# Will this change to a Trainium2 kernel pass its check?

The kernel runs 3 model parts in a row (ast, sdxl, stablelm) on the 8 cores of one Trainium2 chip. It is written with Tile and Bass and kept as a source tree under src/, which a build step joins into one file. The check builds it, runs it in the instruction-level simulator with the race detector on, and compares the outputs with a reference. The source before the change passes.

## The change

~~~diff
--- a/src/ast/attention.py
+++ b/src/ast/attention.py
@@ -20,18 +20,19 @@
     with Section(env, f"a{i}_attention") as s:
         banks = Banks(env)
         made, columns = {}, [slice(j * PART, (j + 1) * PART) for j in range(3)]
-        jobs = [Job(weight, columns[j], 2 + 2 * j, lambda token, j=j: made.update({j: token})) for j in range(3)]
+        jobs = [Job(weight, columns[j], bank, lambda token, j=j: made.update({j: token})) for j, bank in enumerate((4, 6, 2))]
         products.run(s, banks, source.group, jobs, products.halves(cfg.COLS))
         env.stream.signal()
-        keys = [qkv.key(s, banks, 2, rows, slot, made[0], cols.col("b_k", i, rows)) for slot, rows in enumerate((LOW, HIGH))]
-        queries = [qkv.query(s, banks, 4, rows, unit, half, made[1], cols.col("b_q", i, rows)) for unit, rows, half in ((0, LOW, 0), (1, LOW, 1), (2, HIGH, None))]
-        banks.release(2, 2, *keys)
-        banks.release(4, 2, *queries)
+        keys = [qkv.key(s, banks, 4, rows, slot, made[0], cols.col("b_k", i, rows)) for slot, rows in enumerate((LOW, HIGH))]
+        queries = [qkv.query(s, banks, 6, rows, unit, half, made[1], cols.col("b_q", i, rows)) for unit, rows, half in ((0, LOW, 0), (1, LOW, 1), (2, HIGH, None))]
+        banks.release(4, 2, *keys)
+        banks.release(6, 2, *queries)
         units = [Unit(u, slot, outs[u], (queries[u],), (keys[slot],), ()) for u, slot in enumerate((0, 0, 1))]
         s.finish_all(made[2], weight, *source.every)
         work = Attention(s, banks, units)
-        work.ahead(0, *range(6))
-        ready = qkv.value(s, banks, 6, PART, slice(0, 2), made[2], env.tile("vt0"), cols.col("b_v", i))
+        work.ahead(0, 0)
+        ready = qkv.value(s, banks, 2, PART, slice(0, 2), made[2], env.tile("vt0"), 7, cols.col("b_v", i))
+        work.ahead(0, 1, 2)
         for unit in units:
             unit.ready_v = ready
         work.run()
--- a/src/common/qkv.py
+++ b/src/common/qkv.py
@@ -17,18 +17,18 @@
     if bias is None:
         return s.do("dve", env.nc.vector.tensor_scalar_mul, out, src, SCALE, needs=(made,))
     return s.do("dve", env.nc.vector.tensor_scalar, out=out, in0=src, scalar1=bias, scalar2=SCALE, op0=ALU.add, op1=ALU.mult, needs=(made,))
-def value(s, banks, bank, rows, slots, made, vt, bias=None):
-    env, blocks = s.env, TOKENS // PART
-    half = blocks // 2
+def value(s, banks, bank, rows, slots, made, vt, spare, bias=None):
+    env, half = s.env, TOKENS // PART // 2
     flat = evacuate(s, wide(vt[:rows, :]), pair(banks, bank, slice(0, rows)), bias, made)
+    banks.release(bank, 2, flat)
+    out = banks.flat(spare)[:, : half * rows].rearrange("p (b n) -> p b n", n=rows)
     tokens = []
     for i in (0, 1):
-        out = banks.flat(bank + i)[:, : half * rows].rearrange("p (b n) -> p b n", n=rows)
         for b in range(half):
             at = (i * half + b) * PART
-            turned = s.matmul(out[:, b, :], vt[:rows, at : at + PART], env.tile("ident")[:rows, :rows], needs=(flat,), mark=b == half - 1)
+            turned = s.matmul(out[:, b, :], vt[:rows, at : at + PART], env.tile("ident")[:rows, :rows], needs=(flat, *banks.needs(spare)), mark=b == half - 1)
         dst = env.tile("v")[:, i * half : (i + 1) * half, slots, :HEAD]
         tokens.append(s.do("act", env.nc.scalar.copy, dst, out.rearrange("p b (n e) -> p b n e", e=HEAD), needs=(turned,)))
-        banks.release(bank + i, 1, tokens[-1])
+        banks.release(spare, 1, tokens[-1])
     return tokens
 
--- a/src/common/units.py
+++ b/src/common/units.py
@@ -10,7 +10,6 @@
         for b in (
             Buffer(f"weights{i}", [PART, BLOCKS, UNIT], BF16, first, last),
             Buffer(f"rinv{i}", [HEAD, UNIT], F32, first, last),
-            Buffer(f"peaks{i}", [PART, CUTS, 2], F32, first, last),
             Buffer(f"neg{i}", [PART, 8], BF16, first, last),
         )
     ]
@@ -23,26 +22,25 @@
         self.row, self.weighed, self.summed, self.mixed = {}, {}, {}, {}
     def work(self, name, i):
         return self.env.tile(f"{name}{i % BUFS}")
-    def score(self, i, t):
-        s, u, half, bank = self.s, self.units[i], TOKENS // 2, t % 2
-        (b, h), out = divmod(t, 2), self.banks.flat(bank)[:, :half]
-        q, k = self.env.tile("q")[:, u.unit, b * PART : (b + 1) * PART], self.env.tile("k")[:, u.slot, h * half : (h + 1) * half]
-        made = s.matmul(out, q, k, needs=(*u.ready_q, *u.ready_k, *self.banks.needs(bank)), mark=True)
-        self.peak = s.do("dve", self.env.nc.vector.tensor_reduce, out=self.work("peaks", i)[:, b, h : h + 1], in_=out, axis=AXIS.X, op=ALU.max, needs=(made,))
-        self.banks.release(bank, 1, self.peak)
-    def combine(self, i):
-        out, peaks = self.work("neg", i)[:, :CUTS], self.work("peaks", i)[:]
-        self.least = self.s.do("dve", self.env.nc.vector.tensor_reduce, out=out, in_=peaks, axis=AXIS.X, op=ALU.max, negate=True, needs=(self.peak,))
+    def score(self, i, b):
+        s, u, half, bank = self.s, self.units[i], TOKENS // 2, (CUTS * i + b) % 2 * 2
+        q, k, out = self.env.tile("q")[:, u.unit, b * PART : (b + 1) * PART], self.env.tile("k")[:, u.slot, :], self.banks.view(bank, 2)[:, :, :half]
+        needs = (*u.ready_q, *u.ready_k, *self.banks.needs(bank, 2))
+        for h in (0, 1):
+            made = s.matmul(out[:, h, :], q, k[:, h * half : (h + 1) * half], needs=needs, mark=h == 1)
+        least = self.work("neg", i)[:, b : b + 1]
+        self.least = s.do("dve", self.env.nc.vector.tensor_reduce, out=least, in_=out, axis=AXIS.XY, op=ALU.max, negate=True, needs=(made,))
+        self.banks.release(bank, 2, self.least)
     def turn(self, i):
-        s, env, bank = self.s, self.env, 6 + i % 2
+        s, env, bank = self.s, self.env, 7
         neg, row = self.work("neg", i), self.banks.flat(bank)[:1, :UNIT]
         needs = (self.least, *self.banks.needs(bank))
         for b in range(CUTS):
             turned = s.matmul(row[:, b * PART : (b + 1) * PART], neg[:, b : b + 1], env.tile("ident")[:], needs=needs, mark=b == CUTS - 1)
-        self.row[i] = s.do("act", env.nc.scalar.copy, env.tile("q")[HEAD : HEAD + 1, self.units[i].unit, :], row, needs=(turned,))
+        self.row[i] = s.do("dve", env.nc.vector.tensor_copy, env.tile("q")[HEAD : HEAD + 1, self.units[i].unit, :], row, needs=(turned,))
         self.banks.release(bank, 1, self.row[i])
     def weigh(self, i, j):
-        s, u, bank = self.s, self.units[i], 2 + j % 2 * 2
+        s, u, bank = self.s, self.units[i], 4
         out, k = self.banks.view(bank, 2)[:, :, :UNIT], self.env.tile("k")[:, u.slot, :]
         for n in (0, 1):
             at = (2 * j + n) * PART
@@ -51,17 +49,19 @@
         self.weighed[i, j] = token
         self.banks.release(bank, 2, token)
     def sum(self, i, j):
-        s, u, bank = self.s, self.units[i], 6 + i % 2
+        s, u, bank = self.s, self.units[i], 6
         out, v, weights = self.banks.flat(bank)[:, :UNIT], self.env.tile("v"), self.work("weights", i)
         pairs = [(v[:, b, u.slot, :], weights[:, b, :]) for b in (2 * j, 2 * j + 1)]
         needs = (self.weighed[i, j], *u.ready_v, *(self.banks.needs(bank) if j == 0 else ()))
         self.summed[i] = s.accumulate(out, pairs, needs, j == 0, 2 * j + 2 == BLOCKS, 2 * j + 2 == BLOCKS)
+    def log(self, i):
+        sums, needs = self.banks.flat(6)[HEAD:, :UNIT], (self.summed[i], self.mixed.get(i - BUFS))
+        self.logs = self.s.do("act", self.env.nc.scalar.activation, self.work("rinv", i)[:], sums, ACT.Ln, needs=needs)
     def invert(self, i):
-        s, rinv, sums = self.s, self.work("rinv", i), self.banks.flat(6 + i % 2)
-        log = s.do("act", self.env.nc.scalar.activation, rinv[:], sums[HEAD:, :UNIT], ACT.Ln, needs=(self.summed[i], self.mixed.get(i - BUFS)))
-        self.inverse = s.do("act", self.env.nc.scalar.activation, rinv[:], rinv[:], ACT.Exp, scale=-1.0, needs=(log,))
+        rinv = self.work("rinv", i)[:]
+        self.inverse = self.s.do("act", self.env.nc.scalar.activation, rinv, rinv, ACT.Exp, scale=-1.0, needs=(self.logs,))
     def divide(self, i):
-        s, by_core, bank = self.s, "p (s t) -> p s t", 6 + i % 2
+        s, by_core, bank = self.s, "p (s t) -> p s t", 6
         sums, inverse = (ap.rearrange(by_core, t=HALF) for ap in (self.banks.flat(bank)[:HEAD, :UNIT], self.work("rinv", i)[:]))
         out = self.units[i].out
         self.mixed[i] = s.do("dve", self.env.nc.vector.tensor_tensor, out=out[:], in0=sums, in1=inverse, op=ALU.mult, needs=(self.inverse,))
@@ -69,32 +69,32 @@
         s.finish(out, self.mixed[i])
     def ahead(self, i, *blocks):
         if i < len(self.units):
-            for t in blocks:
-                self.score(i, t)
+            for b in blocks:
+                self.score(i, b)
     def run(self):
         n = len(self.units)
-        self.follow(0)
+        self.turn(0)
+        self.ahead(1, 0, 1)
         for i in range(n):
             self.weigh(i, 0)
+            self.ahead(i + 1, 2)
+            if i:
+                self.sum(i - 1, 1)
+                self.sum(i - 1, 2)
+                self.log(i - 1)
             self.weigh(i, 1)
-            self.ahead(i + 1, 2)
+            if i + 1 < n:
+                self.turn(i + 1)
+            self.ahead(i + 2, 0)
             if i:
                 self.invert(i - 1)
                 self.divide(i - 1)
+            self.weigh(i, 2)
             self.sum(i, 0)
-            self.ahead(i + 1, 3)
-            self.weigh(i, 2)
-            self.sum(i, 1)
-            self.ahead(i + 1, 4)
-            self.sum(i, 2)
-            self.ahead(i + 1, 5)
-            if i + 1 < n:
-                self.follow(i + 1)
+            self.ahead(i + 2, 1)
+        self.sum(n - 1, 1)
+        self.sum(n - 1, 2)
+        self.log(n - 1)
         self.invert(n - 1)
         self.divide(n - 1)
-    def follow(self, i):
-        self.combine(i)
-        self.ahead(i + 1, 0)
-        self.turn(i)
-        self.ahead(i + 1, 1)
 
--- a/src/sdxl/attention.py
+++ b/src/sdxl/attention.py
@@ -23,21 +23,21 @@
         made = {}
         def job(j, bank, rows=PART):
             return Job(weight, slice(j * PART, j * PART + rows), bank, lambda token: made.update({j: token}))
-        products.run(s, banks, source.group, [job(0, 2), job(1, 4), job(2, 6)], products.halves(cfg.COLS))
+        products.run(s, banks, source.group, [job(0, 4), job(1, 6), job(2, 2)], products.halves(cfg.COLS))
         env.stream.signal()
-        keys = [qkv.key(s, banks, bank, rows, slot, made[j]) for slot, (j, bank, rows) in enumerate(((0, 2, LOW), (0, 2, HIGH), (2, 6, LOW)))]
-        places = ((1, 4, LOW, 0), (1, 4, LOW, 1), (1, 4, HIGH, 0), (1, 4, HIGH, 1), (2, 6, HIGH, None))
+        keys = [qkv.key(s, banks, bank, rows, slot, made[j]) for slot, (j, bank, rows) in enumerate(((0, 4, LOW), (0, 4, HIGH), (2, 2, LOW)))]
+        places = ((1, 6, LOW, 0), (1, 6, LOW, 1), (1, 6, HIGH, 0), (1, 6, HIGH, 1), (2, 2, HIGH, None))
         queries = [qkv.query(s, banks, bank, rows, unit, half, made[j]) for unit, (j, bank, rows, half) in enumerate(places)]
-        banks.release(2, 2, keys[1])
-        banks.release(4, 2, queries[3])
-        banks.release(6, 2, keys[2], queries[4])
+        banks.release(4, 2, keys[1])
+        banks.release(6, 2, queries[3])
+        banks.release(2, 2, keys[2], queries[4])
         units = [Unit(u, slot, outs[u], (queries[u],), (keys[slot],), ()) for u, slot in enumerate(UNIT_SLOTS)]
         work = Attention(s, banks, units)
-        beside = iter([lambda t=t: work.ahead(0, t, t + 1) for t in (0, 2, 4)])
-        products.run(s, banks, source.group, [job(3, 2), job(4, 4, HEAD)], [range(cfg.COLS)], beside=beside)
-        s.finish_all(made[4], weight, *source.every)
-        ready = qkv.value(s, banks, 2, PART, slice(0, 2), made[3], env.tile("vt0"))
-        ready += qkv.value(s, banks, 4, HEAD, slice(2, 3), made[4], env.tile("vt1"))
+        beside = iter([lambda b=b: work.ahead(0, b) for b in range(3)])
+        products.run(s, banks, source.group, [job(4, 6, HEAD), job(3, 4)], [range(cfg.COLS)], beside=beside)
+        s.finish_all(made[3], weight, *source.every)
+        ready = qkv.value(s, banks, 6, HEAD, slice(2, 3), made[4], env.tile("vt1"), 7)
+        ready += qkv.value(s, banks, 4, PART, slice(0, 2), made[3], env.tile("vt0"), 7)
         for unit in units:
             unit.ready_v = ready
         work.run()
~~~

## Review

The change moves PSUM banks in both attention files, drops the peaks buffers and the function combine, and turns score into one reduction over two banks. This listing asks which files src/ holds, so that the bank tracker and the wait helpers can be found.

~~~text
$ wc -l src/*
    1 src/NAME
   49 src/ast/attention.py
   20 src/ast/config.py
   26 src/ast/layer.py
   35 src/ast/mlp.py
   39 src/ast/plan.py
   46 src/ast/weights.py
  206 src/build.py
   52 src/common/arena.py
   19 src/common/banks.py
   25 src/common/columns.py
   22 src/common/consts.py
   14 src/common/env.py
   18 src/common/exchange.py
   27 src/common/gathered.py
   41 src/common/heads.py
   20 src/common/matmul.py
   62 src/common/mlp.py
   30 src/common/norm.py
   28 src/common/products.py
   14 src/common/project.py
   33 src/common/qkv.py
   70 src/common/section.py
   18 src/common/shapes.py
   19 src/common/shares.py
   32 src/common/softmax.py
   18 src/common/stream.py
   99 src/common/units.py
   40 src/main.py
   20 src/schedule.py
   56 src/sdxl/attention.py
   18 src/sdxl/config.py
   83 src/sdxl/cross.py
   34 src/sdxl/layer.py
   29 src/sdxl/memory.py
   36 src/sdxl/mlp.py
   57 src/sdxl/plan.py
   36 src/sdxl/weights.py
   55 src/stablelm/attention.py
   79 src/stablelm/causal.py
   14 src/stablelm/config.py
   14 src/stablelm/layer.py
   40 src/stablelm/plan.py
   50 src/stablelm/project.py
   45 src/stablelm/rotary.py
   19 src/stablelm/weights.py
 1808 total
~~~

The listing showed 46 paths, among them src/common/banks.py with 19 lines and src/common/section.py with 70. This read of src/common/units.py asks how score, turn, weigh and sum ordered the banks before the change.

~~~text
$ cat -n src/common/units.py | sed -n '1,80p'
1	from src.common.arena import Buffer
2	from src.common.heads import HALF, UNIT
3	from src.common.shapes import ACT, ALU, AXIS, BF16, F32, HEAD, PART, TOKENS
4	BUFS = 2
5	BLOCKS, CUTS = TOKENS // PART, UNIT // PART
6	def buffers(first, last):
7	    return [
8	        b
9	        for i in range(BUFS)
10	        for b in (
11	            Buffer(f"weights{i}", [PART, BLOCKS, UNIT], BF16, first, last),
12	            Buffer(f"rinv{i}", [HEAD, UNIT], F32, first, last),
13	            Buffer(f"peaks{i}", [PART, CUTS, 2], F32, first, last),
14	            Buffer(f"neg{i}", [PART, 8], BF16, first, last),
15	        )
16	    ]
17	class Unit:
18	    def __init__(self, unit, slot, out, ready_q, ready_k, ready_v):
19	        self.unit, self.slot, self.out, self.ready_q, self.ready_k, self.ready_v = unit, slot, out, ready_q, ready_k, ready_v
20	class Attention:
21	    def __init__(self, s, banks, units):
22	        self.s, self.env, self.banks, self.units = s, s.env, banks, units
23	        self.row, self.weighed, self.summed, self.mixed = {}, {}, {}, {}
24	    def work(self, name, i):
25	        return self.env.tile(f"{name}{i % BUFS}")
26	    def score(self, i, t):
27	        s, u, half, bank = self.s, self.units[i], TOKENS // 2, t % 2
28	        (b, h), out = divmod(t, 2), self.banks.flat(bank)[:, :half]
29	        q, k = self.env.tile("q")[:, u.unit, b * PART : (b + 1) * PART], self.env.tile("k")[:, u.slot, h * half : (h + 1) * half]
30	        made = s.matmul(out, q, k, needs=(*u.ready_q, *u.ready_k, *self.banks.needs(bank)), mark=True)
31	        self.peak = s.do("dve", self.env.nc.vector.tensor_reduce, out=self.work("peaks", i)[:, b, h : h + 1], in_=out, axis=AXIS.X, op=ALU.max, needs=(made,))
32	        self.banks.release(bank, 1, self.peak)
33	    def combine(self, i):
34	        out, peaks = self.work("neg", i)[:, :CUTS], self.work("peaks", i)[:]
35	        self.least = self.s.do("dve", self.env.nc.vector.tensor_reduce, out=out, in_=peaks, axis=AXIS.X, op=ALU.max, negate=True, needs=(self.peak,))
36	    def turn(self, i):
37	        s, env, bank = self.s, self.env, 6 + i % 2
38	        neg, row = self.work("neg", i), self.banks.flat(bank)[:1, :UNIT]
39	        needs = (self.least, *self.banks.needs(bank))
40	        for b in range(CUTS):
41	            turned = s.matmul(row[:, b * PART : (b + 1) * PART], neg[:, b : b + 1], env.tile("ident")[:], needs=needs, mark=b == CUTS - 1)
42	        self.row[i] = s.do("act", env.nc.scalar.copy, env.tile("q")[HEAD : HEAD + 1, self.units[i].unit, :], row, needs=(turned,))
43	        self.banks.release(bank, 1, self.row[i])
44	    def weigh(self, i, j):
45	        s, u, bank = self.s, self.units[i], 2 + j % 2 * 2
46	        out, k = self.banks.view(bank, 2)[:, :, :UNIT], self.env.tile("k")[:, u.slot, :]
47	        for n in (0, 1):
48	            at = (2 * j + n) * PART
49	            made = s.matmul(out[:, n, :], k[:, at : at + PART], self.env.tile("q")[:, u.unit, :], needs=(self.row[i], *self.banks.needs(bank, 2)), mark=n == 1)
50	        token = s.do("act", self.env.nc.scalar.activation, self.work("weights", i)[:, 2 * j : 2 * j + 2, :], out, ACT.Exp, needs=(made, self.summed.get(i - BUFS)))
51	        self.weighed[i, j] = token
52	        self.banks.release(bank, 2, token)
53	    def sum(self, i, j):
54	        s, u, bank = self.s, self.units[i], 6 + i % 2
55	        out, v, weights = self.banks.flat(bank)[:, :UNIT], self.env.tile("v"), self.work("weights", i)
56	        pairs = [(v[:, b, u.slot, :], weights[:, b, :]) for b in (2 * j, 2 * j + 1)]
57	        needs = (self.weighed[i, j], *u.ready_v, *(self.banks.needs(bank) if j == 0 else ()))
58	        self.summed[i] = s.accumulate(out, pairs, needs, j == 0, 2 * j + 2 == BLOCKS, 2 * j + 2 == BLOCKS)
59	    def invert(self, i):
60	        s, rinv, sums = self.s, self.work("rinv", i), self.banks.flat(6 + i % 2)
61	        log = s.do("act", self.env.nc.scalar.activation, rinv[:], sums[HEAD:, :UNIT], ACT.Ln, needs=(self.summed[i], self.mixed.get(i - BUFS)))
62	        self.inverse = s.do("act", self.env.nc.scalar.activation, rinv[:], rinv[:], ACT.Exp, scale=-1.0, needs=(log,))
63	    def divide(self, i):
64	        s, by_core, bank = self.s, "p (s t) -> p s t", 6 + i % 2
65	        sums, inverse = (ap.rearrange(by_core, t=HALF) for ap in (self.banks.flat(bank)[:HEAD, :UNIT], self.work("rinv", i)[:]))
66	        out = self.units[i].out
67	        self.mixed[i] = s.do("dve", self.env.nc.vector.tensor_tensor, out=out[:], in0=sums, in1=inverse, op=ALU.mult, needs=(self.inverse,))
68	        self.banks.release(bank, 1, self.mixed[i], self.inverse)
69	        s.finish(out, self.mixed[i])
70	    def ahead(self, i, *blocks):
71	        if i < len(self.units):
72	            for t in blocks:
73	                self.score(i, t)
74	    def run(self):
75	        n = len(self.units)
76	        self.follow(0)
77	        for i in range(n):
78	            self.weigh(i, 0)
79	            self.weigh(i, 1)
80	            self.ahead(i + 1, 2)
~~~

This read asks what flat, view, needs and release do, and whether needs takes a count of banks, as the new score passes two.

~~~text
$ cat -n src/common/banks.py | sed -n '1,19p'
1	from src.common.shapes import F32, PART
2	TILES = ((0, 2), (2, 2), (4, 2), (6, 2))
3	COLUMNS = 512
4	class Banks:
5	    def __init__(self, env):
6	        self.tiles = [(first, count, env.arena.banks(first, [PART, count, COLUMNS], F32)) for first, count in TILES]
7	        self.free = [()] * 8
8	    def view(self, bank, count=1):
9	        for first, n, tile in self.tiles:
10	            if first <= bank and bank + count <= first + n:
11	                return tile[:, bank - first : bank - first + count, :]
12	        raise AssertionError((bank, count))
13	    def flat(self, bank):
14	        return self.view(bank)[:, 0, :]
15	    def needs(self, bank, count=1):
16	        return [token for i in range(bank, bank + count) for token in self.free[i]]
17	    def release(self, bank, count, *tokens):
18	        for i in range(bank, bank + count):
19	            self.free[i] = tokens
~~~

In src/common/banks.py needs(bank, count) joins the tokens of each bank and release replaces them, so counts of two work; units.py put turn and sum on bank 6 + i % 2. This read asks how Section turns needs and mark into waits.

~~~text
$ cat -n src/common/section.py | sed -n '1,70p'
1	ENGINES = ("pe", "act", "dve", "pool")
2	class Token:
3	    def __init__(self, engine, value):
4	        self.engine, self.value = engine, value
5	class Semaphores:
6	    def __init__(self, env, sets=2):
7	        self.sets = [{e: env.tc.alloc_semaphore(f"section{i}_{e}") for e in ENGINES} for i in range(sets)]
8	        self.turn = 0
9	    def take(self):
10	        self.turn += 1
11	        return self.sets[self.turn % len(self.sets)]
12	class Section:
13	    def __init__(self, env, name):
14	        self.env, self.name, self.sems = env, name, env.semaphores.take()
15	        nc = env.nc
16	        self.queues = {"pe": nc.tensor, "act": nc.scalar, "dve": nc.vector, "pool": nc.gpsimd}
17	        self.count, self.seen, self.early = dict.fromkeys(ENGINES, 0), {}, {}
18	        self.used = {e: {} for e in ENGINES}
19	        self.unmarked = False
20	    def __enter__(self):
21	        self.done = {}
22	        self.body = self.env.tc.tile_critical(name=self.name, done=self.done)
23	        self.body.__enter__()
24	        return self
25	    def __exit__(self, *error):
26	        assert error[0] or not self.unmarked, f"{self.name}: the last matmul does not count"
27	        for engine in ENGINES:
28	            tiles = [t for name, t in self.used[engine].items() if name not in self.early]
29	            if self.count[engine]:
30	                self.done.setdefault((self.sems[engine], self.count[engine]), []).extend(t[:] for t in tiles)
31	        for tile, tokens in self.early.values():
32	            for token in tokens:
33	                self.done.setdefault((self.sems[token.engine], token.value), []).append(tile[:])
34	        return self.body.__exit__(*error)
35	    def finish(self, tile, *tokens):
36	        self.early[tile[:].tensor.name] = (tile, tokens)
37	    def finish_all(self, token, *tiles):
38	        for tile in tiles:
39	            self.finish(tile, token)
40	    def need(self, engine, *tokens):
41	        for token in tokens:
42	            if token is not None and self.seen.get((engine, token.engine), 0) < token.value:
43	                self.queues[engine].wait_ge(self.sems[token.engine], token.value)
44	                self.seen[engine, token.engine] = token.value
45	    def touch(self, engine, aps):
46	        for ap in aps:
47	            name = getattr(getattr(ap, "tensor", None), "name", None)
48	            if name in self.env.arena.by_tensor:
49	                self.used[engine][name] = self.env.arena.by_tensor[name]
50	    def mark(self, engine, instruction):
51	        instruction.then_inc(self.sems[engine], 1)
52	        self.count[engine] += 1
53	        return Token(engine, self.count[engine])
54	    def do(self, engine, call, *args, needs=(), **kwargs):
55	        if engine == "pool" and self.count[engine]:
56	            needs = (*needs, Token(engine, self.count[engine]))
57	        self.need(engine, *needs)
58	        self.touch(engine, (*args, *kwargs.values()))
59	        return self.mark(engine, call(*args, **kwargs))
60	    def matmul(self, out, lhs, rhs, start=True, stop=True, needs=(), mark=False):
61	        self.need("pe", *needs)
62	        self.touch("pe", (out, lhs, rhs))
63	        instruction = self.env.nc.tensor.matmul(out, lhsT=lhs, rhs=rhs, start=start, stop=stop)
64	        self.unmarked = not mark
65	        return self.mark("pe", instruction) if mark else None
66	    def accumulate(self, out, pairs, needs=(), start=True, stop=True, mark=True):
67	        last, token = len(pairs) - 1, None
68	        for i, (lhs, rhs) in enumerate(pairs):
69	            token = self.matmul(out, lhs, rhs, start and i == 0, stop and i == last, needs if i == 0 else (), mark and i == last)
70	        return token
~~~

The banks file keeps a list of eight token tuples in free, and its tiles are pairs of banks. This read of src/ast/attention.py asks what follows and precedes the changed lines.

~~~text
$ cat -n src/ast/attention.py | sed -n '1,49p'
1	from src.ast import config as cfg
2	from src.common import heads, products, qkv
3	from src.common.banks import Banks
4	from src.common.gathered import Gathered
5	from src.common.heads import HIGH, LOW
6	from src.common.products import Job
7	from src.common.norm import normalize, turn
8	from src.common.project import add_rows
9	from src.common.section import Section
10	from src.common.shapes import CORES, PART
11	from src.common.units import Attention, Unit
12	def norm(env, i, cols):
13	    columns, normed = Gathered(env, f"a{i}.1", cfg.COLS), env.tile(f"a{i}.n1")
14	    normalize(env, env.tile("a.x")[:], normed[:], cfg.EPS, env.tile("work0"))
15	    turn(env, normed[:], columns.mine, lambda k: cols.col("g_a", i * cfg.COLS + k), lambda k: cols.col("b_a", i * cfg.COLS + k), columns.half)
16	    columns.send()
17	def attend(env, i, cols):
18	    source, weight = Gathered(env, f"a{i}.1", cfg.COLS), env.tile(f"a{i}.wqkv")
19	    outs = [env.tile(f"a{i}.mu{u}") for u in range(3)]
20	    with Section(env, f"a{i}_attention") as s:
21	        banks = Banks(env)
22	        made, columns = {}, [slice(j * PART, (j + 1) * PART) for j in range(3)]
23	        jobs = [Job(weight, columns[j], 2 + 2 * j, lambda token, j=j: made.update({j: token})) for j in range(3)]
24	        products.run(s, banks, source.group, jobs, products.halves(cfg.COLS))
25	        env.stream.signal()
26	        keys = [qkv.key(s, banks, 2, rows, slot, made[0], cols.col("b_k", i, rows)) for slot, rows in enumerate((LOW, HIGH))]
27	        queries = [qkv.query(s, banks, 4, rows, unit, half, made[1], cols.col("b_q", i, rows)) for unit, rows, half in ((0, LOW, 0), (1, LOW, 1), (2, HIGH, None))]
28	        banks.release(2, 2, *keys)
29	        banks.release(4, 2, *queries)
30	        units = [Unit(u, slot, outs[u], (queries[u],), (keys[slot],), ()) for u, slot in enumerate((0, 0, 1))]
31	        s.finish_all(made[2], weight, *source.every)
32	        work = Attention(s, banks, units)
33	        work.ahead(0, *range(6))
34	        ready = qkv.value(s, banks, 6, PART, slice(0, 2), made[2], env.tile("vt0"), cols.col("b_v", i))
35	        for unit in units:
36	            unit.ready_v = ready
37	        work.run()
38	def send(env, i):
39	    outs = [env.tile(f"a{i}.mu{u}") for u in range(3)]
40	    whole, middle = env.tile(f"a{i}.mf"), env.tile(f"a{i}.ms")
41	    env.exchange.swap([[(whole[:, :, h, :], outs[h][:]) for h in (0, 1)], [(middle[:], outs[2][:])]])
42	def out(env, i):
43	    heads.clear_maxima(env)
44	    whole = env.tile(f"a{i}.mf")[:].rearrange("e r h t -> e r (h t)")
45	    middle = env.tile(f"a{i}.ms")[:].rearrange("e (j h) t -> e j (h t)", h=2)
46	    wof, wos = env.tile(f"a{i}.wof"), env.tile(f"a{i}.wos")
47	    terms = [(whole[:, r, :], wof[:, r, :]) for r in range(CORES)]
48	    terms += [(middle[:, j, :], wos[:, j, :]) for j in range(CORES // 2)]
49	    add_rows(env, env.tile("a.x")[:], terms, env.tile("a.bo")[:, i, :])
~~~

This read of src/common/qkv.py asks how key, query and value use their banks.

~~~text
$ cat -n src/common/qkv.py | sed -n '1,33p'
1	from src.common.gathered import GROUP
2	from src.common.heads import HALF, SCALE
3	from src.common.products import pair, wide
4	from src.common.shapes import ACT, ALU, HEAD, PART, SHARD, TOKENS
5	def key(s, banks, bank, rows, slot, made, bias=None):
6	    out = wide(s.env.tile("k")[:HEAD, slot, :])
7	    return evacuate(s, out, pair(banks, bank, rows), bias, made)
8	def evacuate(s, out, src, bias, *needs):
9	    if bias is None:
10	        return s.do("act", s.env.nc.scalar.copy, out, src, needs=needs)
11	    return s.do("act", s.env.nc.scalar.activation, out, src, ACT.Identity, bias=bias, needs=needs)
12	def query(s, banks, bank, rows, unit, half, made, bias=None):
13	    env = s.env
14	    out = env.tile("q")[:HEAD, unit, :].rearrange("p (g r t) -> p g r t", r=GROUP, t=HALF)
15	    src = pair(banks, bank, rows).rearrange("p g (r t) -> p g r t", t=SHARD)
16	    src = env.columns(src, env.odd * HALF, HALF) if half is None else src[..., half * HALF : (half + 1) * HALF]
17	    if bias is None:
18	        return s.do("dve", env.nc.vector.tensor_scalar_mul, out, src, SCALE, needs=(made,))
19	    return s.do("dve", env.nc.vector.tensor_scalar, out=out, in0=src, scalar1=bias, scalar2=SCALE, op0=ALU.add, op1=ALU.mult, needs=(made,))
20	def value(s, banks, bank, rows, slots, made, vt, bias=None):
21	    env, blocks = s.env, TOKENS // PART
22	    half = blocks // 2
23	    flat = evacuate(s, wide(vt[:rows, :]), pair(banks, bank, slice(0, rows)), bias, made)
24	    tokens = []
25	    for i in (0, 1):
26	        out = banks.flat(bank + i)[:, : half * rows].rearrange("p (b n) -> p b n", n=rows)
27	        for b in range(half):
28	            at = (i * half + b) * PART
29	            turned = s.matmul(out[:, b, :], vt[:rows, at : at + PART], env.tile("ident")[:rows, :rows], needs=(flat,), mark=b == half - 1)
30	        dst = env.tile("v")[:, i * half : (i + 1) * half, slots, :HEAD]
31	        tokens.append(s.do("act", env.nc.scalar.copy, dst, out.rearrange("p b (n e) -> p b n e", e=HEAD), needs=(turned,)))
32	        banks.release(bank + i, 1, tokens[-1])
33	    return tokens
~~~

This read of src/sdxl/attention.py asks what lies around the changed lines.

~~~text
$ cat -n src/sdxl/attention.py | sed -n '1,56p'
1	from src.common import heads, products, qkv
2	from src.common.banks import Banks
3	from src.common.gathered import Gathered
4	from src.common.heads import HIGH, LOW
5	from src.common.products import Job
6	from src.common.norm import normalize, turn
7	from src.common.project import add_rows
8	from src.common.section import Section
9	from src.common.shapes import CORES, HEAD, PART
10	from src.common.units import Attention, Unit
11	from src.sdxl import config as cfg
12	UNIT_SLOTS = (0, 0, 1, 1, 2)
13	def norm(env, cols):
14	    columns, normed = Gathered(env, "s.1", cfg.COLS), env.tile("s.n1")
15	    normalize(env, env.tile("s.x")[:], normed[:], cfg.EPS, env.tile("work0"))
16	    turn(env, normed[:], columns.mine, lambda k: cols.col("g_a", k), lambda k: cols.col("b_a", k), columns.half)
17	    columns.send()
18	def attend(env):
19	    source, weight = Gathered(env, "s.1", cfg.COLS), env.tile("s.wqkv")
20	    outs = [env.tile(f"s.mu{u}") for u in range(len(UNIT_SLOTS))]
21	    with Section(env, "s_attention") as s:
22	        banks = Banks(env)
23	        made = {}
24	        def job(j, bank, rows=PART):
25	            return Job(weight, slice(j * PART, j * PART + rows), bank, lambda token: made.update({j: token}))
26	        products.run(s, banks, source.group, [job(0, 2), job(1, 4), job(2, 6)], products.halves(cfg.COLS))
27	        env.stream.signal()
28	        keys = [qkv.key(s, banks, bank, rows, slot, made[j]) for slot, (j, bank, rows) in enumerate(((0, 2, LOW), (0, 2, HIGH), (2, 6, LOW)))]
29	        places = ((1, 4, LOW, 0), (1, 4, LOW, 1), (1, 4, HIGH, 0), (1, 4, HIGH, 1), (2, 6, HIGH, None))
30	        queries = [qkv.query(s, banks, bank, rows, unit, half, made[j]) for unit, (j, bank, rows, half) in enumerate(places)]
31	        banks.release(2, 2, keys[1])
32	        banks.release(4, 2, queries[3])
33	        banks.release(6, 2, keys[2], queries[4])
34	        units = [Unit(u, slot, outs[u], (queries[u],), (keys[slot],), ()) for u, slot in enumerate(UNIT_SLOTS)]
35	        work = Attention(s, banks, units)
36	        beside = iter([lambda t=t: work.ahead(0, t, t + 1) for t in (0, 2, 4)])
37	        products.run(s, banks, source.group, [job(3, 2), job(4, 4, HEAD)], [range(cfg.COLS)], beside=beside)
38	        s.finish_all(made[4], weight, *source.every)
39	        ready = qkv.value(s, banks, 2, PART, slice(0, 2), made[3], env.tile("vt0"))
40	        ready += qkv.value(s, banks, 4, HEAD, slice(2, 3), made[4], env.tile("vt1"))
41	        for unit in units:
42	            unit.ready_v = ready
43	        work.run()
44	def send(env):
45	    outs = [env.tile(f"s.mu{u}") for u in range(len(UNIT_SLOTS))]
46	    whole, middle = env.tile("s.mf"), env.tile("s.ms")
47	    places = [(whole[rows, :, half, :], outs[2 * i + half][:]) for i, rows in enumerate((LOW, HIGH)) for half in (0, 1)]
48	    env.exchange.swap([places, [(middle[:], outs[4][:])]])
49	def out(env):
50	    heads.clear_maxima(env)
51	    whole = env.tile("s.mf")[:].rearrange("e r h t -> e r (h t)")
52	    middle = env.tile("s.ms")[:].rearrange("e (j h) t -> e j (h t)", h=2)
53	    wof, wos = env.tile("s.wof"), env.tile("s.wos")
54	    terms = [(whole[:, r, :], wof[:, r, :]) for r in range(CORES)]
55	    terms += [(middle[:, j, :], wos[:, j, :]) for j in range(CORES // 2)]
56	    add_rows(env, env.tile("s.x")[:], terms, env.tile("s.bo")[:])
~~~

This read of src/common/products.py asks how run uses bank, jobs order and beside, since the change reorders jobs and their banks.

~~~text
$ cat -n src/common/products.py | sed -n '1,28p'
1	import itertools
2	from src.common.gathered import GROUP
3	from src.common.shapes import SHARD
4	PIECE = GROUP * SHARD
5	class Job:
6	    def __init__(self, weight, cols, bank, done):
7	        self.weight, self.cols, self.bank, self.done = weight, cols, bank, done
8	        self.rows = cols.stop - cols.start
9	def run(s, banks, moving, jobs, rounds, ready=lambda k: (), beside=iter(())):
10	    for part in rounds:
11	        last = part is rounds[-1]
12	        for job in jobs:
13	            for i in (0, 1):
14	                out = banks.flat(job.bank + i)[: job.rows, :PIECE]
15	                for k in part:
16	                    begin, end = part is rounds[0] and k == part[0], last and k == part[-1]
17	                    needs = (*ready(k), *(banks.needs(job.bank + i) if begin else ()))
18	                    made = s.matmul(out, job.weight[:, k, job.cols], moving(k, i), begin, end, needs, end and i == 1)
19	                for other in itertools.islice(beside, 1):
20	                    other()
21	            if last:
22	                job.done(made)
23	def halves(depth):
24	    return [range(depth // 2), range(depth // 2, depth)]
25	def pair(banks, bank, rows):
26	    return banks.view(bank, 2)[rows, :, :PIECE]
27	def wide(ap):
28	    return ap.rearrange("p (i n) -> p i n", n=PIECE)
~~~

section.py showed that need waits on the tokens passed to it, those of the same engine too, and that do adds a token of its own for pool; products.run, qkv.value and both attention files are read. This grep asks for peaks, value calls, imports of Attention, qkv and units, calls of follow, combine and ahead, BUFS, CUTS, neg, rinv and weights, and for AXIS.XY.

~~~text
$ grep -rnE 'peaks|[.]value\(|import.*(Attention|qkv|units)|[.]follow\(|[.]combine\(|BUFS|CUTS|\.ahead\(|\(Attention\)|AXIS\.XY|neg\{|"neg|rinv|weights\{i' src
src/main.py:6:from src.common import consts, heads, mlp, units
src/sdxl/cross.py:56:    nc, weights, rinv, mixed = env.nc, env.tile("s.cp"), env.tile("s.crinv"), env.tile("s.cmix")
src/sdxl/cross.py:63:        inverse = rinv[:, first : first + 2 * PER].rearrange("p (i j) -> p i j", i=2)[:, :, :, None]
src/sdxl/plan.py:29:        Buffer("s.crinv", [SHARD, 2 * pairs], F32, "s.cross", "s.cross"),
src/sdxl/attention.py:1:from src.common import heads, products, qkv
src/sdxl/attention.py:10:from src.common.units import Attention, Unit
src/sdxl/attention.py:36:        beside = iter([lambda t=t: work.ahead(0, t, t + 1) for t in (0, 2, 4)])
src/sdxl/attention.py:39:        ready = qkv.value(s, banks, 2, PART, slice(0, 2), made[3], env.tile("vt0"))
src/sdxl/attention.py:40:        ready += qkv.value(s, banks, 4, HEAD, slice(2, 3), made[4], env.tile("vt1"))
src/common/units.py:4:BUFS = 2
src/common/units.py:5:BLOCKS, CUTS = TOKENS // PART, UNIT // PART
src/common/units.py:9:        for i in range(BUFS)
src/common/units.py:11:            Buffer(f"weights{i}", [PART, BLOCKS, UNIT], BF16, first, last),
src/common/units.py:12:            Buffer(f"rinv{i}", [HEAD, UNIT], F32, first, last),
src/common/units.py:13:            Buffer(f"peaks{i}", [PART, CUTS, 2], F32, first, last),
src/common/units.py:14:            Buffer(f"neg{i}", [PART, 8], BF16, first, last),
src/common/units.py:25:        return self.env.tile(f"{name}{i % BUFS}")
src/common/units.py:31:        self.peak = s.do("dve", self.env.nc.vector.tensor_reduce, out=self.work("peaks", i)[:, b, h : h + 1], in_=out, axis=AXIS.X, op=ALU.max, needs=(made,))
src/common/units.py:34:        out, peaks = self.work("neg", i)[:, :CUTS], self.work("peaks", i)[:]
src/common/units.py:35:        self.least = self.s.do("dve", self.env.nc.vector.tensor_reduce, out=out, in_=peaks, axis=AXIS.X, op=ALU.max, negate=True, needs=(self.peak,))
src/common/units.py:38:        neg, row = self.work("neg", i), self.banks.flat(bank)[:1, :UNIT]
src/common/units.py:40:        for b in range(CUTS):
src/common/units.py:41:            turned = s.matmul(row[:, b * PART : (b + 1) * PART], neg[:, b : b + 1], env.tile("ident")[:], needs=needs, mark=b == CUTS - 1)
src/common/units.py:50:        token = s.do("act", self.env.nc.scalar.activation, self.work("weights", i)[:, 2 * j : 2 * j + 2, :], out, ACT.Exp, needs=(made, self.summed.get(i - BUFS)))
src/common/units.py:60:        s, rinv, sums = self.s, self.work("rinv", i), self.banks.flat(6 + i % 2)
src/common/units.py:61:        log = s.do("act", self.env.nc.scalar.activation, rinv[:], sums[HEAD:, :UNIT], ACT.Ln, needs=(self.summed[i], self.mixed.get(i - BUFS)))
src/common/units.py:62:        self.inverse = s.do("act", self.env.nc.scalar.activation, rinv[:], rinv[:], ACT.Exp, scale=-1.0, needs=(log,))
src/common/units.py:65:        sums, inverse = (ap.rearrange(by_core, t=HALF) for ap in (self.banks.flat(bank)[:HEAD, :UNIT], self.work("rinv", i)[:]))
src/common/units.py:76:        self.follow(0)
src/common/units.py:80:            self.ahead(i + 1, 2)
src/common/units.py:85:            self.ahead(i + 1, 3)
src/common/units.py:88:            self.ahead(i + 1, 4)
src/common/units.py:90:            self.ahead(i + 1, 5)
src/common/units.py:92:                self.follow(i + 1)
src/common/units.py:96:        self.combine(i)
src/common/units.py:97:        self.ahead(i + 1, 0)
src/common/units.py:99:        self.ahead(i + 1, 1)
src/common/softmax.py:7:def negated_max(env, out, scores, axis=AXIS.XY):
src/common/softmax.py:18:def mix(env, out, rinv, blocks):
src/common/softmax.py:23:    inverse = rinv[:, :n]
(56 lines in all)
~~~

The last grep listed no user of peaks, follow, combine or qkv.value outside the changed files within the 40 lines shown, and softmax.py line 7 already names AXIS.XY. This read asks how negated_max reduces over XY.

~~~text
$ cat -n src/common/softmax.py | sed -n '1,32p'
1	from src.common.matmul import Wide
2	from src.common.shapes import ACT, ALU, AXIS, F32, HEAD, PART
3	def masked(env, psum, lhs, rhs, at, mask):
4	    size = mask.shape[1]
5	    env.nc.tensor.matmul(psum, lhsT=lhs, rhs=rhs, start=True, stop=False)
6	    env.nc.tensor.matmul(psum[:, at : at + size], lhsT=env.tile("ident")[:size, :size], rhs=mask, start=False, stop=True)
7	def negated_max(env, out, scores, axis=AXIS.XY):
8	    env.nc.vector.tensor_reduce(out=out, in_=scores, axis=axis, op=ALU.max, negate=True)
9	def to_row(env, columns, out):
10	    row, at = env.arena.psum("one", [PART, 512], F32), 0
11	    for column in columns:
12	        size = column.shape[0]
13	        env.nc.tensor.matmul(row[:1, at : at + size], lhsT=column, rhs=env.tile("ident")[:size, :size], start=True, stop=True)
14	        at += size
15	    env.nc.vector.tensor_copy(out, row[:1, :at])
16	def exponential(env, out, scores):
17	    env.nc.scalar.activation(out, scores, ACT.Exp)
18	def mix(env, out, rinv, blocks):
19	    n = out.shape[1] if len(out.shape) == 2 else out.shape[1] * out.shape[2]
20	    sums = env.arena.psum("one", [PART, 512], F32)
21	    for b, (values, weights, first) in enumerate(blocks):
22	        env.nc.tensor.matmul(sums[:, first:n], lhsT=values, rhs=weights, start=b == 0, stop=b == len(blocks) - 1)
23	    inverse = rinv[:, :n]
24	    env.nc.scalar.activation(inverse, sums[HEAD:, :n], ACT.Ln)
25	    env.nc.scalar.activation(inverse, inverse, ACT.Exp, scale=-1.0)
26	    shape = (lambda ap: ap) if len(out.shape) == 2 else (lambda ap: ap.rearrange("p (s t) -> p s t", t=out.shape[2]))
27	    env.nc.vector.tensor_tensor(out=out, in0=shape(sums[:HEAD, :n]), in1=shape(inverse), op=ALU.mult)
28	def wide_scores(env, rows, lhs, rhs, pieces, size):
29	    scores = Wide(env, rows, pieces, size)
30	    for i in range(pieces):
31	        env.nc.tensor.matmul(scores.piece(i), lhsT=lhs(i), rhs=rhs(i), start=True, stop=True)
32	    return scores
~~~

XY is a default in softmax.py line 7. The grep had 56 lines, so callers may be hidden. This short grep asks for every use of peaks in src.

~~~text
$ grep -rnE 'peaks|qkv\.value|import.* Unit|\.value\(s' src
src/sdxl/attention.py:10:from src.common.units import Attention, Unit
src/sdxl/attention.py:39:        ready = qkv.value(s, banks, 2, PART, slice(0, 2), made[3], env.tile("vt0"))
src/sdxl/attention.py:40:        ready += qkv.value(s, banks, 4, HEAD, slice(2, 3), made[4], env.tile("vt1"))
src/common/units.py:13:            Buffer(f"peaks{i}", [PART, CUTS, 2], F32, first, last),
src/common/units.py:31:        self.peak = s.do("dve", self.env.nc.vector.tensor_reduce, out=self.work("peaks", i)[:, b, h : h + 1], in_=out, axis=AXIS.X, op=ALU.max, needs=(made,))
src/common/units.py:34:        out, peaks = self.work("neg", i)[:, :CUTS], self.work("peaks", i)[:]
src/common/units.py:35:        self.least = self.s.do("dve", self.env.nc.vector.tensor_reduce, out=out, in_=peaks, axis=AXIS.X, op=ALU.max, negate=True, needs=(self.peak,))
src/ast/attention.py:11:from src.common.units import Attention, Unit
src/ast/attention.py:34:        ready = qkv.value(s, banks, 6, PART, slice(0, 2), made[2], env.tile("vt0"), cols.col("b_v", i))
~~~

peaks appeared in common/units.py alone, on lines 13, 31, 34 and 35. The reads hold banks.py, section.py, qkv.py, products.py and both changed attention files whole, and units.py up to line 80. What does the check report for the changed kernel?

## Verdict

1. The change gives scores banks 0-1 and 2-3, weights 4-5, sums 6 and turns 7, reduces over XY without peaks, copies the row on dve and sums across iterations. Old scores used banks 0 and 1, with sums and turns on 6 + i % 2.
2. Banks: section.py 40-44 waits on tokens of banks.py 15-19. Scores need least; weigh needs the previous exp; sum(i,0) follows divide(i-1), whose release holds mixed and inverse, and inverse follows log. In value, flat frees the source pair before bank 7 is written, even for source 6-7, and the second half needs the first copy. Closed.
3. neg: score(i+2,0) follows turn(i+1); its reduction waits for a later pe count than turn(i). Closed. The last least of unit i precedes its turn. Closed.
4. weights: exp(i) needs summed[i-2], final after sum(i-2,2) in iteration i-1. rinv: log(i) needs mixed[i-2]. Closed.
5. Early finish: made[3] is now the last sdxl job (products.py 12-22), made[2] the last ast job. Closed.
6. Deadlock: tokens exist before they are needed, so waits follow emission order. Closed.
7. peaks occur in units.py alone. For XY, softmax.py 7 defaults to it, so acceptance is likely.
8. The change likely passes.

Forecast: passes.

## The check

~~~text
tile_stack_ast_sdxl_stablelm.py: 44 modules, 1648 lines
Relative error of output 0 in the simulator: 3.859e-03
Relative error of output 1 in the simulator: 4.687e-03
Relative error of output 2 in the simulator: 4.704e-03
1 passed
~~~

## What the pass rests on

The check reported 1 passed with relative errors from 3.859e-03 to 4.704e-03, so the XY reduction is accepted. Bank 7 now takes both halves of the transposes; this read asks which needs guard its reuse on the changed lines of value.

~~~text
$ cat -n src/common/qkv.py | sed -n '18,34p'
18	        return s.do("dve", env.nc.vector.tensor_scalar_mul, out, src, SCALE, needs=(made,))
19	    return s.do("dve", env.nc.vector.tensor_scalar, out=out, in0=src, scalar1=bias, scalar2=SCALE, op0=ALU.add, op1=ALU.mult, needs=(made,))
20	def value(s, banks, bank, rows, slots, made, vt, spare, bias=None):
21	    env, half = s.env, TOKENS // PART // 2
22	    flat = evacuate(s, wide(vt[:rows, :]), pair(banks, bank, slice(0, rows)), bias, made)
23	    banks.release(bank, 2, flat)
24	    out = banks.flat(spare)[:, : half * rows].rearrange("p (b n) -> p b n", n=rows)
25	    tokens = []
26	    for i in (0, 1):
27	        for b in range(half):
28	            at = (i * half + b) * PART
29	            turned = s.matmul(out[:, b, :], vt[:rows, at : at + PART], env.tile("ident")[:rows, :rows], needs=(flat, *banks.needs(spare)), mark=b == half - 1)
30	        dst = env.tile("v")[:, i * half : (i + 1) * half, slots, :HEAD]
31	        tokens.append(s.do("act", env.nc.scalar.copy, dst, out.rearrange("p b (n e) -> p b n e", e=HEAD), needs=(turned,)))
32	        banks.release(spare, 1, tokens[-1])
33	    return tokens
~~~

Line 29 of qkv.py makes the transposes wait on flat and on banks.needs(spare), while line 32 releases bank 7 with the act copy. This run asks whether the second half's wait for the first half's copy is what keeps bank 7 safe.

In value, both halves of the transposed values now use the one spare bank 7. banks.needs(spare) on line 29 makes the pe transposes of the second half wait for the act copy that reads the first half. Without it for i == 1, pe waits on flat alone, which it has already met, and overwrites bank 7 with no order against that act read. The race detector should report a race between a matmul write and an act read of the tile bank6.

~~~diff
--- a/src/common/qkv.py
+++ b/src/common/qkv.py
@@ -26,7 +26,7 @@
     for i in (0, 1):
         for b in range(half):
             at = (i * half + b) * PART
-            turned = s.matmul(out[:, b, :], vt[:rows, at : at + PART], env.tile("ident")[:rows, :rows], needs=(flat, *banks.needs(spare)), mark=b == half - 1)
+            turned = s.matmul(out[:, b, :], vt[:rows, at : at + PART], env.tile("ident")[:rows, :rows], needs=(flat, *(banks.needs(spare) if i == 0 else ())), mark=b == half - 1)
         dst = env.tile("v")[:, i * half : (i + 1) * half, slots, :HEAD]
         tokens.append(s.do("act", env.nc.scalar.copy, dst, out.rearrange("p b (n e) -> p b n e", e=HEAD), needs=(turned,)))
         banks.release(spare, 1, tokens[-1])
~~~

The build should succeed and the run should fail with a PsumBankConflict on the PSUM tile bank6 between a pe matmul of the second half and the act copy of the first half in value.

~~~text
tile_stack_ast_sdxl_stablelm.py: 44 modules, 1648 lines
E   concourse.bass_interp.WorkerRaceCondition: Worker process crashed during simulation: 1 (exit code 1), 2 (exit code 1), 3 (exit code 1), 4 (exit code 1), 5 (exit code 1), 6 (exit code 1), 7 (exit code 1), 8 (exit code 1)
E   Worker 1 raised bass_rust.PsumBankConflict: PSUM bank conflict (core 0): Activation READ(bank6_211) and the earlier PE WRITE(bank6_211) both use PSUM bank 7, partitions 0-31, and nothing orders them: the earlier instruction is PE instruction #60 and engine Activation is only synchronized with PE instructions through #57. Two engines may not access one 2048-byte PSUM bank within the same 32-partition quadrant at the same time, reads included and whether or not their bytes overlap (here partitions 0-127 on PE and 0-127 on Activation): the bank is one single-ported RAM per partition and the hardware does not arbitrate. On trn2 the NEFF runs to completion and NRT reports TRAINIUM_NC_ERROR_TYPE_PSUM_COLLISION (NRT_EXEC_COMPLETED_WITH_ERR, code 1004), a colliding read can return corrupted data and a colliding Activation or DVE write is mostly dropped; measured for every pairing of a PE write, an Activation read or write and a DVE read or write in one block, clean across quadrants and across banks. Order the two with a semaphore wait, or put them on different banks. (neuron-cc's schedul
E   Prior Instruction I-276 :  PE Matmult out=[dt.float32@bank6_211_set+768:[[1024, 128], [1, 128]]] in=[dt.bfloat16@ident_121_set:[[128, 128], [1, 128]], dt.bfloat16@vt0_263_set+640:[[768, 128], [1, 128]]] start_tensor_calc=True stop_tensor_calc=True tile_size=(128, 128) tile_position=(0, 0)  update:S[section1_pe]++1 layer=timed_kernel/a0.qkv
E   Current Instruction I-273 : ACT TensorCopy wait:S[section1_pe]>=5 out=[dt.bfloat16@v_110_set:[[3072, 128], [512, 3], [128, 2], [1, 64]]] in=[dt.float32@bank6_211_set+512:[[1024, 128], [1, 384]]]  update:S[section1_act]++1 layer=timed_kernel/a0.qkv
E   Prior WRITE AP: PhysicalAccessPattern(ap=[[1024, 128], [1, 128]], offset=768, dtype=dt.float32, dynamic_ap_info=None, memref='bank6_211', memsetref='bank6_211_set', shape_register=None, bass_ap=None)
E   Current READ AP: PhysicalAccessPattern(ap=[[1024, 128], [1, 384]], offset=512, dtype=dt.float32, dynamic_ap_info=None, memref='bank6_211', memsetref='bank6_211_set', shape_register=None, bass_ap=None)
E   Prior Instruction Traceback:
E     File "test_sim_stack_ast_sdxl_stablelm.py", line 1161, in test_tile_stack_ast_sdxl_stablelm
E       _rtest()
E     File "test_sim_stack_ast_sdxl_stablelm.py", line 867, in test_tile_stack_ast_sdxl_stablelm
E       _ret = tile_stack_ast_sdxl_stablelm_kernel(tc, ins, outs)
E     File "src/main.py:40, in tile_stack_ast_sdxl_stablelm_kernel
E       schedule__run(env, LAYERS)
E     File "src/schedule.py:18, in schedule__run
E       work[stage]()
E     File "src/ast/layer.py:12, in <lambda>
E       work[f"a{i}.{name}"] = lambda i=i, stage=stage: stage(env, i, cols)
E     File "src/ast/attention.py:34, in ast_attention__attend
E       ready = common_qkv__value(s, banks, 2, common_shapes__PART, slice(0, 2), made[2], env.tile("vt0"), 7, cols.col("b_v", i))
E     File "src/common/qkv.py:29, in common_qkv__value
E       turned = s.matmul(out[:, b, :], vt[:rows, at : at + common_shapes__PART], env.tile("ident")[:rows, :rows], needs=(flat, *(banks.needs(spare) if i == 0 else ())), mark=b == half - 1)
E     File "src/common/section.py:63, in matmul
E       instruction = self.env.nc.tensor.matmul(out, lhsT=lhs, rhs=rhs, start=start, stop=stop)
E   Current Instruction Traceback:
E     File "test_sim_stack_ast_sdxl_stablelm.py", line 1161, in test_tile_stack_ast_sdxl_stablelm
E       _rtest()
E     File "test_sim_stack_ast_sdxl_stablelm.py", line 867, in test_tile_stack_ast_sdxl_stablelm
E       _ret = tile_stack_ast_sdxl_stablelm_kernel(tc, ins, outs)
E     File "src/main.py:40, in tile_stack_ast_sdxl_stablelm_kernel
E       schedule__run(env, LAYERS)
E     File "src/schedule.py:18, in schedule__run
E       work[stage]()
E     File "src/ast/layer.py:12, in <lambda>
E       work[f"a{i}.{name}"] = lambda i=i, stage=stage: stage(env, i, cols)
E     File "src/ast/attention.py:34, in ast_attention__attend
E       ready = common_qkv__value(s, banks, 2, common_shapes__PART, slice(0, 2), made[2], env.tile("vt0"), 7, cols.col("b_v", i))
E     File "src/common/qkv.py:31, in common_qkv__value
E       tokens.append(s.do("act", env.nc.scalar.copy, dst, out.rearrange("p b (n e) -> p b n e", e=common_shapes__HEAD), needs=(turned,)))
E     File "src/common/section.py:59, in do
E       return self.mark(engine, call(*args, **kwargs))
E   (The other workers' errors are in this exception's `raised`, and on stderr.)
1 failed
~~~

## Why

In the changed src/common/qkv.py, value transposes both halves into bank 7, part of tile bank6. There, banks.needs(spare) makes the pe matmuls of the second half wait for the act copy of the first half. The changed kernel passed with that wait. Dropping it for i == 1 failed in a0.qkv: worker 1 raised PsumBankConflict, as nothing ordered pe matmul #60, which wrote bank 7, and the act copy, which was synchronized with pe only through #57. The runs do not isolate the other handovers, such as those of banks 4 and 6 or neg.

Here value's two transposed halves held on separate banks without that wait in the source before the change, held on one bank with it, and failed on one bank when it was dropped.

Read before the verdict: src/common/units.py:1-80, src/common/banks.py:1-19, src/common/section.py:1-70, src/ast/attention.py:1-49, src/common/qkv.py:1-33, src/sdxl/attention.py:1-56, src/common/products.py:1-28, src/common/softmax.py:1-32.
